# Will this change to a Trainium2 kernel pass its check?

The kernel runs 4 model parts in a row (aimv2, gmlpb, mamba370, rnnt) on the 8 cores of one Trainium2 chip. It is written with Tile and Bass and kept as a source tree under src/, which a build step joins into one file. The check builds it, runs it in the instruction-level simulator with the race detector on, and compares the outputs with a reference. The source before the change passes.

## The change

~~~diff
--- a/src/aimv2/attention.py
+++ b/src/aimv2/attention.py
@@ -59,7 +59,7 @@
                 qkv_weight(k, WEIGHTS[i], w[WEIGHTS[i]])
         k.stream.issue("wo0")
         k.core = nc.sync.partition_id()
-        k.stream.issue("up2")
+        k.stream.issue("up1")
         k.pool.hold(nc.tensor, ready)
         k.pool.hold(nc.scalar, ready)
         k.pool.hold(nc.vector, ready)
@@ -83,41 +83,37 @@
                     at = [int(n) for n in name[len(kind):].split("_")]
                     (attend.turned if kind == "T" and len(at) == 2 else steps[kind])(*at)
         pid = nc.gpsimd.partition_id()
+        run(FRONT)
+        permuted = permute(k)
         rows = vectors.load(k, vector_lane, pid)
-        run(FRONT)
         s.need(nc.gpsimd, "SQ7")
         k.pool.hold(nc.gpsimd)
         consts.rest(k)
         k.pool.hold(nc.gpsimd)
-        permute(k, range(4, 8))
-        permuted = k.pool.n
         s.need(nc.gpsimd, "SC9")
         own = own_rows(k, own_lane, pid)
         run(frames())
         turn, banks = Turn(k), [k.bank[b] for b in range(5) if b != attend.bank["P8"]]
         s.need(nc.tensor, "X9_2", "C9_0")
-        k.pool.hold(nc.tensor, permuted)
         vector_lane.hold(nc.tensor, rows)
         spread = vectors.spread_out(k, k.bank[5], vectors.spread(k, k.bank[5]))
-        turn.tiles(banks, 4)
+        k.pool.hold(nc.tensor, permuted)
+        turned = turn.tiles(banks, 0)
         k.pe.hold(nc.sync)
-        k.stream.issue("gate3")
-        s.need(nc.gpsimd, "V9", "q2")
-        permute(k, range(4))
-        left = k.pool.n
-        vector_lane.hold(nc.gpsimd, rows)
-        turned = [turn.copy(nc.vector, k.dve) for _ in range(4)]
+        k.stream.issue("gate2")
+        turned = turn.tiles(banks, 4)
         k.act.hold(nc.tensor, spread)
         s.need(nc.tensor, "PD1", "PD2", "CN2")
         columns = vectors.turn(k, k.bank[5:7])
         warm(k, k.bank[7], 5)
-        finished(k, ["wp0", "wp1", "prow"], (k.pool, left), (vector_lane, rows))
-        finished(k, "wposT", turned[-1])
+        finished(k, ["wp0", "wp1"], (k.pool, permuted))
+        finished(k, "prow", (vector_lane, rows))
+        finished(k, "wposT", *turned)
         finished(k, "send1a", s.at["PD1"])
         finished(k, "send1b", s.at["PD2"])
         finished(k, ["rows", "cols", "urows", "ucols"], (vector_lane, rows), (k.dve, columns))
         finished(k, ["brows", "blhs", "spread", "h0"], (vector_lane, rows), (k.act, spread))
         finished(k, ["xo_0", "xo_1"], (own_lane, own))
-        finished(k, [f"bank{b}" for b in range(8)], (k.pe, k.pe.n), turned[-1], (k.dve, columns), (k.act, spread))
+        finished(k, [f"bank{b}" for b in range(8)], (k.pe, k.pe.n), *turned, (k.dve, columns), (k.act, spread))
         behind(k)
 
--- a/src/aimv2/dense.py
+++ b/src/aimv2/dense.py
@@ -7,14 +7,13 @@
 from src.common.section import behind as ending, finished, section
 from src.gmlpb import dense_in, offset
 from src.gmlpb.loads import constants
-from src.gmlpb.position import Turn
 from src.mamba370 import weights
-EARLY = 3
+EARLY = 4
 ISSUE = {1: "down01", 2: "win1", 4: "win2", 5: "down10"}
 def dense(k):
     nc = k.nc
     with section(k, "aimv2_dense"):
-        own, turn = Own(k), Turn(k)
+        own = Own(k)
         sums = Steps(k)
         for h in (1, 0):
             for c in range(4):
@@ -31,7 +30,6 @@
         k.stream.issue("wpg")
         ready = [own.last_turn(k.bank[6])]
         own.root()
-        turn.tiles(k.bank[4:6], 0)
         for lane, c in ready:
             lane.hold(nc.tensor, c)
         gate_up.ahead(k, 0, (k.bank[0], k.bank[1]))
@@ -39,8 +37,6 @@
         gate_up.ahead(k, 1, (k.bank[2], k.bank[3]))
         k.stream.take(nc.vector)
         nc.scalar.preload_act_table_set(SILU)
-        for _ in range(2):
-            copied = turn.copy(nc.scalar, k.act)
         def behind(g):
             if g in ISSUE:
                 k.stream.issue(ISSUE[g])
@@ -51,7 +47,6 @@
         ready = gate_up.gate_up(k, ready, behind)
         nc.scalar.preload_act_table_set(LN_EXP)
         k.act(nc.scalar.activation(k["hf"][:], k["spread"][:, vectors.A_LOG], ACT.Exp))
-        copied[0].hold(nc.tensor, copied[1])
         k.dve.hold(nc.tensor, ready[-2])
         weights.tap_diagonals(k)
         pieces = [(k.bank[6], slice(0, 384)), (k.bank[4], slice(384, 512))]
@@ -81,19 +76,14 @@
         for lane, c in added:
             lane.hold(nc.tensor, c)
         counts = dense_in.first_half(k, banks)
-        k.act.hold(nc.tensor, done[1])
-        turn.tiles(seconds[0:2], 2)
         pairs = (k.bank[6], k.bank[4]), seconds[0:2]
         sums = gate_up.later(k, 0, pairs[0])
         k.pe.hold(nc.sync, sums[1])
         k.stream.issue("wout1")
         gelued = list(dense_in.gelu_first(k, counts, banks))
-        for _ in range(2):
-            turned = turn.copy(nc.vector, k.dve)
-        turned[0].hold(nc.tensor, turned[1])
+        k.act.hold(nc.tensor, done[1])
         gate_up.later(k, 1, pairs[1], 0, EARLY)
         end = gate_up.later_out(k, 0, pairs[0], sums)
-        finished(k, "wposT", turned)
         for b, c in zip((0, 3, 1, 2), [done[2], *gelued]):
             finished(k, f"bank{b}", (k.act, c))
         finished(k, ["bank4", "bank6", "hid"], (k.dve, end))
--- a/src/gmlpb/plan.py
+++ b/src/gmlpb/plan.py
@@ -1,8 +1,8 @@
-from src.common.arena import CONST, EXTRA, RECV
+from src.common.arena import CONST, EXTRA, RECV, RING, SLOT
 from src.common.arena import WORK as W
 from src.common.dims import ABC, BF16, CORES, F32
 from src.gmlpb.config import DIM, HALF, OURS, RUN, RUNS, T, TILES
-WPP = [W + 12352, W + 13888, W + 16640, W + 18176, *(EXTRA + 1536 * i for i in range(4))]
+WPP = [*(RING + 13 * SLOT + 1536 * i for i in range(4)), *(EXTRA + 1536 * i for i in range(4))]
 PLAN = {
     **{f"wpp{i}": (WPP[i], [ABC, RUNS, CORES * RUN], BF16) for i in range(8)},
     "y1": (W + 15552, [ABC, DIM], BF16),
--- a/src/gmlpb/position.py
+++ b/src/gmlpb/position.py
@@ -1,8 +1,8 @@
 from src.common.dims import ABC, BF16
 from src.gmlpb.config import RUN, RUNS
-def permute(k, tiles):
+def permute(k):
     g, copy = k.nc.gpsimd, k.nc.gpsimd.tensor_copy
-    for t in tiles:
+    for t in range(8):
         name = f"wp{t // 4}"
         k.stream.ready(g, name)
         src, out = k[name][:, t % 4, :], k[f"wpp{t}"][:].rearrange("p q (c t) -> p q c t", t=RUN)
@@ -10,21 +10,22 @@
         copy(out[:, :, :, 0:10], src[:, 0:480].rearrange("p (i c j) -> p j c i", i=10, c=8))
         copy(out[:, 0:4, :, 10], src[:, 480:512].rearrange("p (c r) -> p r c", c=8))
         copy(out[:, 4:6, :, 10], last[:, :, 0:2].rearrange("p c r -> p r c"))
-        k.pool(copy(out[:, :, :, 11:16], last[:, :, 2:32].rearrange("p c (t q) -> p q c t", q=RUNS)))
+        c = k.pool(copy(out[:, :, :, 11:16], last[:, :, 2:32].rearrange("p c (t q) -> p q c t", q=RUNS)))
+    return c
 class Turn:
     def __init__(self, k):
-        self.k, self.open = k, []
+        self.k, self.at = k, []
     def tiles(self, banks, first):
-        k = self.k
-        for t, bank in enumerate(banks, first):
+        k, nc = self.k, self.k.nc
+        for i, bank in enumerate(banks):
+            t = first + i
+            if len(self.at) >= len(banks):
+                lane, c = self.at[-len(banks)]
+                lane.hold(nc.tensor, c)
             ps = bank[:].bitcast(BF16)[:, 0:RUNS * ABC].rearrange("p (q t) -> p q t", q=RUNS)
             for q in range(RUNS):
-                last = k.nc.tensor.transpose(ps[:, q], k[f"wpp{t}"][:, q, :], k["ident"][0:ABC, 0:ABC])
-            self.open.append((t, ps, k.pe(last)))
-    def copy(self, engine, lane):
-        k = self.k
-        t, ps, count = self.open.pop(0)
-        k.pe.hold(engine, count)
-        copy = engine.copy if engine is k.nc.scalar else engine.tensor_copy
-        return lane, lane(copy(k["wposT"][:, :, ABC * t:ABC * t + ABC], ps))
+                last = nc.tensor.transpose(ps[:, q], k[f"wpp{t}"][:, q, :], k["ident"][0:ABC, 0:ABC])
+            k.pe.hold(nc.vector, k.pe(last))
+            self.at.append((k.dve, k.dve(nc.vector.tensor_copy(k["wposT"][:, :, ABC * t:ABC * t + ABC], ps))))
+        return self.at[-1:]
 
~~~

## Review

The change moves the permute and Turn work of the position weights, and moves wpp0 to wpp3 into the stream ring. How is the attention section ordered before the change?

~~~text
$ cat -n src/aimv2/attention.py | sed -n '1,80p'
1	from src.aimv2.attend import Attend
2	from src.aimv2.config import TILES
3	from src.aimv2.loads import gain, own_rows, qkv_weight, x_tile
4	from src.aimv2.norm import Norm
5	from src.aimv2.qkv import Heads
6	from src.common import consts, vectors
7	from src.common.dims import LN_EXP
8	from src.common.lanes import Steps
9	from src.common.pe import warm
10	from src.common.section import behind, finished, section
11	from src.gmlpb.position import Turn, permute
12	WEIGHTS = {1: "k", 2: "q", 3: "v"}
13	FRONT = ("SQ0", "SQ1", "RT0", "SC0", "RT1", "T0", "SC1", "T1", "D0", "SQ2", "Wk", "D1", "RT2", "SC2", "k0a", "SQ3", "T2", "Wq", "RT3", "Ek0a",
14	         "D2", "q0a", "SC3", "SQ5", "T3", "Eq0a", "SQ4", "D3", "RT4", "SQ6", "SC4", "k0b", "SC5", "Ek0b", "T4", "SQ7", "q0b", "SQ8", "D4", "T5",
15	         "Eq0b", "RT6", "SC6", "D5", "SC7", "T6", "V0", "D6", "SQ9", "T7", "V1", "RT8", "D7", "SC8", "V2", "SC9", "T8", "D8", "V3", "T9", "k1", "D9",
16	         "Ek1", "EV0", "M0_0", "R0_0", "k2", "Ek2", "M0_1", "R0_1", "M0_2", "R0_2", "G0", "M1_0", "R1_0", "M1_1", "R1_1")
17	BEHIND = {0: ("V4", "V5"), 1: ("V6", "V7", "V8", "V9"), 2: ("q1",), 5: ("q2",), 6: ("CP0",), 10: ("CP1",)}
18	ACT_FIRST = {7: ("CN0",)}
19	ACT_AMONG = {2: ("EV1", "EV2"), 3: ("Eq1",), 6: ("Eq2",)}
20	DVE_EARLY = {7: ("PD0",)}
21	DVE_LAST = {5: ("CL0",), 9: ("CL1",)}
22	def frames():
23	    out = []
24	    for f in range(TILES + 1):
25	        here, before, last = f < TILES, f >= 1, f >= 2
26	        out += ACT_FIRST.get(f, ())
27	        if here and f > 1:
28	            out += [f"{step}{f}_{j}" for j in range(2) for step in "MR"]
29	        out += DVE_EARLY.get(f, ())
30	        if before:
31	            out += [f"X{f - 1}_0", *ACT_AMONG.get(f, ())]
32	        if last:
33	            out += [f"T{f - 2}_0", f"C{f - 2}_0", f"T{f - 2}_1"]
34	        if before:
35	            out += [f"X{f - 1}_1", f"X{f - 1}_2"]
36	        if last:
37	            out.append(f"C{f - 2}_1")
38	        if here and f:
39	            out += [f"M{f}_2", f"R{f}_2", f"G{f}"]
40	        out += DVE_LAST.get(f, ())
41	        if f >= 3:
42	            out.append(f"P{f - 3}")
43	        out += BEHIND.get(f, ())
44	    return out + ["CN1", "CL2", "T9_0", "C9_0", "T9_1", "C9_1", "PD1", "P8", "CP2", "CN2", "P9", "PD2"]
45	def attention(k):
46	    nc = k.nc
47	    with section(k, "aimv2_attention"):
48	        s = Steps(k)
49	        norm, attend = Norm(k, s), Attend(k, s, range(5))
50	        heads = Heads(k, s)
51	        nc.scalar.preload_act_table_set(LN_EXP)
52	        ready = consts.first(k)
53	        ga, w, own_lane, vector_lane = k.io[TILES], dict(zip("kqv", k.io[TILES + 1:TILES + 4])), k.io[TILES + 4], k.io[TILES + 5]
54	        for i in range(TILES):
55	            x_tile(k, i)
56	            if i == 0:
57	                gain(k, ga)
58	            if i in WEIGHTS:
59	                qkv_weight(k, WEIGHTS[i], w[WEIGHTS[i]])
60	        k.stream.issue("wo0")
61	        k.core = nc.sync.partition_id()
62	        k.stream.issue("up2")
63	        k.pool.hold(nc.tensor, ready)
64	        k.pool.hold(nc.scalar, ready)
65	        k.pool.hold(nc.vector, ready)
66	        warm(k, k.bank[7], 8)
67	        ga.hold(nc.gpsimd)
68	        s.mark("ga", k.pool, nc.gpsimd.tensor_copy(k["ga"][:], k["garows"][:]))
69	        heads.scale("v", w["v"], nc.gpsimd, k.pool)
70	        steps = {"SQ": norm.square, "RT": norm.root, "SC": norm.scale, "D": norm.drain, "V": heads.values, "EV": heads.values_out,
71	                 "M": attend.scores, "R": attend.reduce, "G": attend.gather, "X": attend.weights, "T": norm.turn, "C": attend.copy, "P": attend.product,
72	                 "CL": attend.close, "CP": attend.spread, "CN": attend.spread_out, "PD": attend.place}
73	        def run(names):
74	            for name in names:
75	                if name in ("Wk", "Wq"):
76	                    heads.scale(name[1], w[name[1]], nc.vector, k.dve)
77	                elif name[0] in "kq":
78	                    heads.project(name)
79	                elif name[0:2] in ("Ek", "Eq"):
80	                    heads.project_out(name[1:])
~~~

The lines showed the set-up and FRONT order, with k.stream.issue at 60 for wo0 and at 62 for up2. The section's end is next: where do the permute, the turns, the finished calls and behind stand?

~~~text
$ cat -n src/aimv2/attention.py | sed -n '80,125p'
80	                    heads.project_out(name[1:])
81	                else:
82	                    kind = name.rstrip("0123456789_")
83	                    at = [int(n) for n in name[len(kind):].split("_")]
84	                    (attend.turned if kind == "T" and len(at) == 2 else steps[kind])(*at)
85	        pid = nc.gpsimd.partition_id()
86	        rows = vectors.load(k, vector_lane, pid)
87	        run(FRONT)
88	        s.need(nc.gpsimd, "SQ7")
89	        k.pool.hold(nc.gpsimd)
90	        consts.rest(k)
91	        k.pool.hold(nc.gpsimd)
92	        permute(k, range(4, 8))
93	        permuted = k.pool.n
94	        s.need(nc.gpsimd, "SC9")
95	        own = own_rows(k, own_lane, pid)
96	        run(frames())
97	        turn, banks = Turn(k), [k.bank[b] for b in range(5) if b != attend.bank["P8"]]
98	        s.need(nc.tensor, "X9_2", "C9_0")
99	        k.pool.hold(nc.tensor, permuted)
100	        vector_lane.hold(nc.tensor, rows)
101	        spread = vectors.spread_out(k, k.bank[5], vectors.spread(k, k.bank[5]))
102	        turn.tiles(banks, 4)
103	        k.pe.hold(nc.sync)
104	        k.stream.issue("gate3")
105	        s.need(nc.gpsimd, "V9", "q2")
106	        permute(k, range(4))
107	        left = k.pool.n
108	        vector_lane.hold(nc.gpsimd, rows)
109	        turned = [turn.copy(nc.vector, k.dve) for _ in range(4)]
110	        k.act.hold(nc.tensor, spread)
111	        s.need(nc.tensor, "PD1", "PD2", "CN2")
112	        columns = vectors.turn(k, k.bank[5:7])
113	        warm(k, k.bank[7], 5)
114	        finished(k, ["wp0", "wp1", "prow"], (k.pool, left), (vector_lane, rows))
115	        finished(k, "wposT", turned[-1])
116	        finished(k, "send1a", s.at["PD1"])
117	        finished(k, "send1b", s.at["PD2"])
118	        finished(k, ["rows", "cols", "urows", "ucols"], (vector_lane, rows), (k.dve, columns))
119	        finished(k, ["brows", "blhs", "spread", "h0"], (vector_lane, rows), (k.act, spread))
120	        finished(k, ["xo_0", "xo_1"], (own_lane, own))
121	        finished(k, [f"bank{b}" for b in range(8)], (k.pe, k.pe.n), turned[-1], (k.dve, columns), (k.act, spread))
122	        behind(k)
~~~

The ring's own constants are not yet printed. Which source lines define or use RING, SLOT and EXTRA?

~~~text
$ grep -rnE '\b(RING|SLOT|EXTRA|SLOTS)\b' src
src/main.py:25:    k.stream = Stream(k, schedule.LOADS, schedule.SLOT)
src/aimv2/plan.py:2:from src.common.arena import CONST, EXTRA, RECV
src/aimv2/plan.py:24:    "send1b": (EXTRA + 6144, [128, 8, D], BF16),
src/schedule.py:16:SLOT = [*range(14), 1,
src/common/arena.py:8:RING = 86 * KB
src/common/arena.py:9:SLOT = 8 * KB
src/common/arena.py:10:SLOTS = 14
src/common/arena.py:11:EXTRA = RING + SLOT * SLOTS
src/common/stream.py:1:from src.common.arena import RING, SLOT, SLOTS
src/common/stream.py:7:        self.lane = [Lane(k.tc, f"slot{s}") for s in range(SLOTS + 1)]
src/common/stream.py:24:        return self.k.place(name, RING + SLOT * s, shape)
src/gmlpb/plan.py:1:from src.common.arena import CONST, EXTRA, RECV
src/gmlpb/plan.py:5:WPP = [W + 12352, W + 13888, W + 16640, W + 18176, *(EXTRA + 1536 * i for i in range(4))]
src/mamba370/plan.py:1:from src.common.arena import CONST, EXTRA, RECV
src/mamba370/plan.py:35:    "send5_0": (EXTRA + 6144, [128, CORES, AB], BF16),
src/mamba370/plan.py:36:    "send5_1": (EXTRA + 7168, [128, CORES, AB], BF16),
~~~

The grep showed RING at 86 KB, SLOT 8 KB and 14 slots, so slot 13 is the one the new WPP line uses. Which loads take slot 13 and in what order does schedule.py give the loads?

~~~text
$ cat -n src/schedule.py | sed -n '1,60p'
1	from src.aimv2 import loads as aimv2_loads
2	from src.aimv2.attention import attention
3	from src.aimv2.dense import dense
4	from src.common import exchange, outputs
5	from src.gmlpb import loads as gmlpb_loads
6	from src.gmlpb.config import RUN
7	from src.gmlpb.dense_out import dense_out
8	from src.gmlpb.spatial import spatial
9	from src.mamba370 import loads as mamba_loads
10	from src.mamba370.sequence import sequence
11	from src.rnnt.last import last
12	from src.rnnt import loads as rnnt_loads
13	LOADS = [*gmlpb_loads.POSITION, *aimv2_loads.FIRST, *mamba_loads.W_IN, *aimv2_loads.DOWN[0],
14	         *gmlpb_loads.W_IN, gmlpb_loads.W_OUT[0], aimv2_loads.DOWN[1][0], gmlpb_loads.W_OUT[1], aimv2_loads.DOWN[1][1], mamba_loads.W_OUT[2], aimv2_loads.DOWN[1][2],
15	         *mamba_loads.W_OUT[:2], *rnnt_loads.GATES[2:], *rnnt_loads.GATES[:2], *rnnt_loads.DENSE]
16	SLOT = [*range(14), 1,
17	        0, 2, 3,
18	        4, 5, 6,
19	        7, 0, 2, 14,
20	        8, 10, 9,
21	        0, 11, 13, 12,
22	        2, 7, 1, 14,
23	        10, 3, 13, 12, 0]
24	def run(k):
25	    attention(k)
26	    turn = "R e S t -> S e R t"
27	    exchange.send(k, (k["recv1a"][:], k["send1a"][:], turn), (k["recv1b"][:], k["send1b"][:], turn))
28	    dense(k)
29	    exchange.send(k, (k["recv2"][:], k["gvn"][:].rearrange("p (s f) -> p s f", s=8), f"R (t q) S f -> S (R t) q f;t={RUN}"))
30	    spatial(k)
31	    exchange.send(k, *[(k[f"recv3_{q}"][:], k[f"send3_{q}"][:], "R f S t -> S f R t") for q in range(2)])
32	    dense_out(k)
33	    exchange.send(k, (k["recv4"][:], k["send4"][:], "R p q l -> S p R q l"))
34	    arrived = k.nc.gpsimd.tensor_copy(k["ghalf"][0:1, 0:1], k["recv4"][0:1, 0, 0, 0:1])
35	    early = outputs.gather_early(k, arrived)
36	    sequence(k)
37	    exchange.send(k, *[(k[f"recv5_{f}"][:], k[f"send5_{f}"][:], "R p S l -> S p R l") for f in range(2)])
38	    arrived = k.nc.gpsimd.tensor_copy(k["ghalf"][0:1, 1:2], k["recv5_1"][0:1, 0, 0:1])
39	    with k.tc.issue_after(arrived.ins):
40	        exchange.send(k, *[(k[f"recvb_{i}"][:], k[f"sendb_{i}"][:], "R p S q l -> S p R q l") for i in range(2)])
41	    outputs.store_early(k, *early)
42	    last(k)
43	    outputs.late(k, arrived)
~~~

The grep showed the old WPP line at plan.py line 5. Which other tiles of the gmlpb plan lie in the same work bytes and which tiles are declared here?

~~~text
$ cat -n src/gmlpb/plan.py | sed -n '1,50p'
1	from src.common.arena import CONST, EXTRA, RECV
2	from src.common.arena import WORK as W
3	from src.common.dims import ABC, BF16, CORES, F32
4	from src.gmlpb.config import DIM, HALF, OURS, RUN, RUNS, T, TILES
5	WPP = [W + 12352, W + 13888, W + 16640, W + 18176, *(EXTRA + 1536 * i for i in range(4))]
6	PLAN = {
7	    **{f"wpp{i}": (WPP[i], [ABC, RUNS, CORES * RUN], BF16) for i in range(8)},
8	    "y1": (W + 15552, [ABC, DIM], BF16),
9	    "wposT": (W + 20480, [128, RUNS, T], BF16),
10	    "goff": (W + 29696, [128, 2, T], BF16),
11	    "wsum": (CONST + 4448, [ABC, CORES], F32),
12	    "wdiag": (W + 62720, [ABC + 1, CORES, ABC], BF16),
13	    "brow": (W + 47872, [128, HALF], BF16),
14	    "gxn": (W + 50976, [ABC, DIM], BF16),
15	    "ghT": (W + 52000, [128, 4, ABC], BF16),
16	    "gstats": (W + 52768, [ABC, 32], F32),
17	    "gv": (W + 52896, [ABC, HALF], BF16),
18	    "send3_0": (W + 52896, [128, CORES, ABC], BF16),
19	    "send3_1": (W + 54432, [128, CORES, ABC], BF16),
20	    "prod": (W + 55968, [128, TILES, ABC], BF16),
21	    "gvn": (W + 59040, [ABC, HALF], BF16),
22	    "uT": (W + 62112, [128, TILES, ABC], BF16),
23	    "recv2": (RECV + 2560, [128, RUNS, OURS], BF16),
24	    "recv3_0": (RECV + 5632, [128, CORES, ABC], BF16),
25	    "recv3_1": (RECV + 7168, [128, CORES, ABC], BF16),
26	}
~~~

The grep showed send1b at EXTRA + 6144 in the aimv2 plan. Where do the remaining aimv2 tiles lie?

~~~text
$ cat -n src/aimv2/plan.py | sed -n '1,70p'
1	from src.aimv2.config import DIM, T, TILES
2	from src.common.arena import CONST, EXTRA, RECV
3	from src.common.arena import WORK as W
4	from src.common.dims import ABC, BF16, D, F32, OWN
5	XN, NP, NT = 4, 3, 3
6	PLAN = {
7	    "hT": (W, [128, 8, T], BF16),
8	    "wqkv": (W + 20480, [128, 3, 8, 128], BF16),
9	    "qT": (W + 26624, [128, T], BF16),
10	    "kT": (W + 29184, [128, T], BF16),
11	    "v": (W + 31744, [128, 10, 128], BF16),
12	    "garows": (W + 34400, [128, 8], BF16),
13	    "ga": (W + 34400 + 256, [128, 8], F32),
14	    "stats1": (W + 34688, [128, 2, 16], F32),
15	    "junk": (W + 34816, [128, DIM], BF16),
16	    "squares": (W + 31744, [128, DIM], BF16),
17	    **{f"xn{i}": (W + 36864 + 2048 * i, [128, DIM], BF16) for i in range(XN)},
18	    **{f"xt{i}": (W + 45056 + 2048 * i, [128, DIM], BF16) for i in range(TILES)},
19	    **{f"p{i}": (W + 36864 + 2560 * i, [128, T], BF16) for i in range(NP)},
20	    **{f"pT{i}": (W + 45056 + 2560 * i, [128, TILES, 128], BF16) for i in range(NT)},
21	    "diag": (W + 52736, [128, 4, 128], BF16),
22	    "rb": (W + 53760, [128, 512], F32),
23	    "send1a": (RECV + 14848, [128, 8, ABC], BF16),
24	    "send1b": (EXTRA + 6144, [128, 8, D], BF16),
25	    "mx": (CONST + 5216, [128, 10, 4], F32),
26	    "nm": (CONST + 5376, [128, 10], F32),
27	    "rinv": (CONST + 5440, [128, 10], F32),
28	    "sums": (CONST + 4480, [128, 10, 4], F32),
29	    "recv1a": (RECV, [128, 8, ABC], BF16),
30	    "recv1b": (RECV + 1536, [128, 8, D], BF16),
31	    "x1_0": (W, [ABC, DIM], F32),
32	    "x1_1": (W + 4096, [128, 512], F32),
33	    "h2_0": (W + 6144, [ABC, DIM], BF16),
34	    "h2_1": (W + 8192, [128, 512], BF16),
35	    "h2T": (W + 9216, [128, 8, OWN], BF16),
36	    "y0_0": (W + 12352, [ABC, DIM], BF16),
37	    "y0_1": (W + 14400, [128, 512], BF16),
38	    "stats2": (W + 15424, [128, 16], F32),
39	    "hid": (W + 32768, [128, 22, OWN], BF16),
40	    "sg0": (W + 39808, [128, 3, OWN], BF16),
41	    "sg1": (W + 40768, [128, 3, OWN], BF16),
42	    "x1p": (W + 39808, [ABC, 512], F32),
43	    "dth": (W + 6144, [128, 5, D], BF16),
44	    "dpart": (W + 39808, [128, 5, D], F32),
45	    "xo_0": (W + 59136, [ABC, DIM], BF16),
46	    "xo_1": (W + 61184, [128, 512], BF16),
47	}
~~~

plan.py and the diff showed wpp0 to wpp3 moving to RING + 13 * SLOT. Which loads come in which order in aimv2, as FIRST is built?

~~~text
$ grep -rnE '^(POSITION|FIRST|DOWN|W_IN|W_OUT|GATES|DENSE)|wo0|up2|up1|gate2|gate3|wp0|wp1|slice|\[\(|^    \(' src/aimv2/loads.py
3:ALL = slice(None)
5:    return lambda k: [(ALL, k.ins[name][k0:k1, lo:lo + n].rearrange("(k p) n -> p k n", p=128))]
7:    return lambda k: [((ALL, i), k.ins[f"aimv2_w_{m}"][:, lo:lo + n].rearrange("(k p) n -> p k n", p=128)) for i, m in enumerate(("gate", "up"))]
9:    return lambda k: [((ALL, slice(0, cnt)), k.ins["aimv2_w_down"][1024 * j:1024 * j + 128 * cnt, 512 * n:512 * n + 512].rearrange("(k p) n -> p k n", p=128))]
10:FIRST = [(f"wo{j}", [128, 4, 1024], _cols("aimv2_w_o", 0, 1024, 512 * j, 512 * j + 512)) for j in range(2)]
12:    FIRST += [(f"{m}{_j}", [128, 8, 512], _cols(f"aimv2_w_{m}", 512 * _j, 512)) for m in ("gate", "up")]
13:FIRST += [("gu5", [128, 2, 8, 256], _two(2560, 256))]
14:DOWN = [[(f"down{n}{j}", [128, 8, 512], _down(n, j, cnt)) for j, cnt in enumerate((8, 8, 6))] for n in range(2)]
~~~

Slot 13 seems to be up4's, after the attention loads. The section machinery decides the tile lifetimes: what do section, finished and behind do?

~~~text
$ cat -n src/common/section.py | sed -n '1,80p'
1	from contextlib import contextmanager
2	@contextmanager
3	def section(k, name):
4	    for lane in k.lanes:
5	        lane.restart()
6	    k.stream.restart()
7	    k.used, k.early, done = {}, {}, {}
8	    with k.tc.tile_critical(name=name, done=done):
9	        yield
10	        ends = [(lane, lane.n) for lane in k.lanes if lane.n and lane not in k.loose]
11	        for tensor_name, tensor in k.used.items():
12	            for lane, count in k.early.get(tensor_name, ends):
13	                done.setdefault((lane.sem, count), []).append(tensor[:])
14	        for lane in k.lanes:
15	            if lane.n:
16	                done.setdefault((lane.sem, lane.n), [])
17	    k.used = None
18	def finished(k, names, *at):
19	    last = {}
20	    for lane, count in at:
21	        last[lane] = max(count, last.get(lane, 0))
22	    at = tuple(last.items())
23	    for n in [names] if isinstance(names, str) else names:
24	        k.early[n] = at
25	def behind(k):
26	    t = k["scrap"]
27	    k.dve(k.nc.vector.memset(t[0:1, 0:1], 0.0))
28	    k.act(k.nc.scalar.copy(t[32:33, 0:1], k["eps"][32:33, :]))
29	    if k.pool.n:
30	        k.pool.hold(k.nc.gpsimd)
31	        k.pool(k.nc.gpsimd.memset(t[64:65, 0:1], 0.0))
~~~

Hazards so far: (a) bytes of slot 13, (b) pool count permuted now lies before consts.rest, (c) the later vectors.load, (d) Turn's banks and wposT. What do load, spread, spread_out and turn of vectors.py read, write and wait for?

~~~text
$ cat -n src/common/vectors.py | sed -n '1,80p'
1	import concourse.bass as bass
2	from src.common.arena import CONST, RECV
3	from src.common.dims import BF16, F32, SEQ
4	from src.common.pe import flip, flip_out
5	FIRST = {"gmlpb_g_a0": 0, "gmlpb_b_a0": 4, "mamba370_g_a": 8, "mamba370_g_o": 16, "taps": 32, "rnnt_g_m": 48, "rnnt_b_m": 52, "rnnt_b_mup": 56,
6	         "rnnt_b_in": 72, "rnnt_b_o": 84, "aimv2_g_m": 88, "own_g_o": 96}
7	ROWS = 98
8	DT_BIAS, A_LOG, SKIP, B_S = slice(0, 4), slice(4, 8), slice(8, 10), slice(10, 202)
9	PLAN = {
10	    "rows": (CONST + 3488, [ROWS, 128], BF16),
11	    "cols": (CONST + 768, [128, ROWS], F32),
12	    "urows": (CONST + 4032, [14, 128], BF16),
13	    "ucols": (CONST + 4384, [128, 14], F32),
14	    "brows": (RECV + 10240, [65, 202], BF16),
15	    "blhs": (RECV + 10752, [65, 128], BF16),
16	    "spread": (CONST + 4672, [128, 202], BF16),
17	    "prow": (RECV + 8704, [128, 768], BF16),
18	    "hf": (CONST + 4352, [128, 4], F32),
19	    "h0": (CONST + 1664, [SEQ, 512], BF16),
20	    "ghalf": (CONST + 4640, [128, 4], F32),
21	}
22	def column(k, name, n):
23	    return k["cols"][:, FIRST[name]:FIRST[name] + n]
24	def load(k, lane, pid):
25	    nc, ins, rows = k.nc, k.ins, k["rows"]
26	    start = nc.gpsimd.dma_start
27	    for name, at, cols in (("brows", slice(0, 65), slice(0, 202)), ("blhs", slice(0, 65), slice(0, 128))):
28	        c = k.pool(nc.gpsimd.memset(k[name][at, cols], 0.0))
29	    k.pool.hold(nc.gpsimd, c)
30	    for row, cols in ((0, slice(0, 128)), (32, slice(0, 64)), (64, slice(64, 128))):
31	        k.pool(nc.gpsimd.memset(k["blhs"][row:row + 1, cols], 1.0))
32	    for name, lo in FIRST.items():
33	        if name == "own_g_o":
34	            lane.dma(start(out=rows[lo:lo + 2, :], in_=ins["mamba370_g_o"][bass.ds(pid * 256, 256)].rearrange("(k p) -> k p", p=128)))
35	        elif name != "taps":
36	            src = ins[name].rearrange("(k p) -> k p", p=128)
37	            lane.dma(start(out=rows[lo:lo + src.shape[0], :], in_=src))
38	    taps, lo = ins["mamba370_taps"], FIRST["taps"]
39	    for f in range(2):
40	        lane.dma(start(out=rows[lo + 4 * f:lo + 4 * f + 4, :], in_=taps[:, bass.ds(pid * 256 + 128 * f, 128)]))
41	        lane.dma(start(out=rows[lo + 8 + 4 * f:lo + 12 + 4 * f, :], in_=taps[:, 2048 + 128 * f:2176 + 128 * f]))
42	    b_in = ins["gmlpb_b_in0"][0:1536]
43	    lane.dma(start(out=k["urows"][0:8, :], in_=b_in.rearrange("(c f) -> c f", f=192)[:, 0:128]))
44	    lane.dma(start(out=k["urows"][8:12, :].rearrange("j (h f) -> j h f", h=2), in_=b_in.rearrange("(j h f) -> j h f", h=2, f=192)[:, :, 128:192]))
45	    g, b = (ins[f"gmlpb_{n}_s0"][bass.ds(pid * 192, 192)] for n in "gb")
46	    lane.dma(start(out=k["urows"][12:13, :], in_=g[0:128].unsqueeze(0)))
47	    for i in range(2):
48	        lane.dma(start(out=k["urows"][13:14, 64 * i:64 * i + 64], in_=g[128:192].unsqueeze(0)))
49	    lane.dma(start(out=k["brows"][0:1, B_S], in_=b.unsqueeze(0)))
50	    lane.dma(start(out=k["prow"][96:97, :], in_=ins["gmlpb_b_pos0"].rearrange("t o -> o t")))
51	    for n, cols in (("dt_bias", DT_BIAS), ("a_log", A_LOG)):
52	        lane.dma(start(out=k["brows"][0:1, cols], in_=ins[f"mamba370_{n}"].unsqueeze(0)))
53	    for i in range(2):
54	        lane.dma(start(out=k["brows"][32 + 32 * i:33 + 32 * i, SKIP], in_=ins["mamba370_skip"].rearrange("(f i) -> i f", i=2)[i:i + 1], allow_slow_non_contiguous=True))
55	    lane.dma(start(out=k["h0"][:], in_=ins["rnnt_h0"]))
56	    return lane.n
57	def spread(k, bank):
58	    return k.pe(k.nc.tensor.matmul(bank[:, 0:202], k["blhs"][:], k["brows"][:], start=True, stop=True))
59	def spread_out(k, bank, count):
60	    k.pe.hold(k.nc.scalar, count)
61	    k.act.hold(k.nc.scalar, k.act(k.nc.scalar.copy(k["spread"][:], bank[:, 0:202])))
62	    return k.act(k.nc.scalar.copy(k["spread"][96:97, B_S], k["ones"][96:97, 0:1].to_broadcast([1, 192])))
63	def turn(k, banks):
64	    view, c = flip(k, banks[0], k["rows"], ROWS, 1)
65	    flip_out(k, k["cols"][:].unsqueeze(1), view, c)
66	    view, c = flip(k, banks[1], k["urows"], 14, 1)
67	    return flip_out(k, k["ucols"][:].unsqueeze(1), view, c)
~~~

vectors.load has pool memsets of blhs at lines 28 and 31 which now stand after permute, so the count permuted no longer covers them; spread reads blhs on the tensor queue. Where in src does the lane of the pool engine get a hold, so that later waits on the pool count are seen?

~~~text
$ grep -rnE 'pool\.hold|pool\.n' src
src/aimv2/dense.py:64:        k.pool.hold(nc.tensor, diagonal)
src/aimv2/attention.py:63:        k.pool.hold(nc.tensor, ready)
src/aimv2/attention.py:64:        k.pool.hold(nc.scalar, ready)
src/aimv2/attention.py:65:        k.pool.hold(nc.vector, ready)
src/aimv2/attention.py:89:        k.pool.hold(nc.gpsimd)
src/aimv2/attention.py:91:        k.pool.hold(nc.gpsimd)
src/aimv2/attention.py:93:        permuted = k.pool.n
src/aimv2/attention.py:99:        k.pool.hold(nc.tensor, permuted)
src/aimv2/attention.py:107:        left = k.pool.n
src/common/section.py:29:    if k.pool.n:
src/common/section.py:30:        k.pool.hold(k.nc.gpsimd)
src/common/consts.py:19:    k.pool.hold(g, c)
src/common/consts.py:22:        k.pool.hold(g, c)
src/common/consts.py:26:    k.pool.hold(g, k.pool(g.memset(t, 1.0)))
src/common/consts.py:35:    k.pool.hold(g, k.pool(g.memset(t, 0.0)))
src/common/consts.py:37:        k.pool.hold(g, k.pool(g.affine_select(out=t, in_=t, compare_op=ALU.not_equal, fill=1.0, base=shift, pattern=[[-1, 4]], channel_multiplier=1)))
src/common/vectors.py:29:    k.pool.hold(nc.gpsimd, c)
src/rnnt/last.py:28:        k.pool.hold(nc.vector, padded)
~~~

The step files of attention, attend.py and qkv.py among them, could give the tensor queue another wait. Which frame steps of attend.py run on or wait for the pool?

~~~text
$ grep -rnE 'pool|gpsimd' src/aimv2/attend.py
(nothing)
~~~

attend.py names no pool use; qkv.py is another file behind FRONT. Which of its steps use the pool lane or the gpsimd queue?

~~~text
$ grep -rnE 'pool|gpsimd|need|mark|lane' src/aimv2/qkv.py
8:    def scale(self, w, lane, engine, mine):
10:        lane.hold(engine)
11:        s.need(engine, "ga")
17:        s.mark("W" + w, mine, last)
20:        s.need(nc.tensor, "W" + name[0], *[f"D{i}" for i in range(c0 // 128, (c0 + n) // 128)])
24:        s.mark(name, k.pe, last)
27:        s.need(nc.scalar, name)
28:        s.mark("E" + name, k.act, nc.scalar.mul(k[name[0] + "T"][:, c0:c0 + n], k.bank[BANK[name]][:, 0:n], SCALE if name[0] == "q" else 1.0))
32:        s.need(nc.tensor, "Wv", f"D{i}")
37:        s.mark(f"V{i}", k.pe, last)
40:        s.need(nc.scalar, f"V{r0 + cnt - 1}")
41:        s.mark(f"EV{g}", k.act, nc.scalar.copy(k["v"][:, r0:r0 + cnt, :], k.bank[VBANK[g]][:, 0:128 * cnt].rearrange("p (r e) -> p r e", e=128)))
~~~

In qkv.py scale takes its engine as an argument; the other waits shown are on nc.tensor and nc.scalar. Does the wait on permuted, now an earlier pool count, leave the blhs memsets unordered with spread's matmul?

## Verdict

1. The change runs permute before vectors.load and consts.rest, puts wpp0 to wpp3 in slot 13, does all the turns in attention and sets EARLY to 4.
2. Slot 13: schedule.py gives it first to load index 13; attention now issues only up to gate2, and plan.py shows no other aimv2 or gmlpb tile there. The section's default ends likely order wpp0 to wpp3 before the later load.
3. wposT overlays wqkv, qT and kT. The transposes follow those matmuls on the tensor queue, and the vector copies wait for the transposes, so this likely holds.
4. The heaviest risk is blhs. vectors.py lines 28 and 31 write it with pool memsets; line 58 reads it in spread's matmul. Before, permuted was taken after load, consts.rest and permute, and attention.py line 99 held the tensor queue on it before spread. Now permuted is the count of permute, before these memsets, and its hold also stands after spread. attend.py has no pool use and qkv.py's pool work is the scale of v, ahead of load.
5. What remains is the wait on vector_lane. Its DMA starts follow the line 31 memsets without a pool hold; line 29 covers only line 28. A DMA start likely does not wait for them. The detector's rule was not seen. Result: data race on blhs.

Forecast: data race.

## The check

~~~text
tile_stack_aimv2_gmlpb_mamba370_rnnt.py: 51 modules, 2266 lines
E   concourse.bass_interp.WorkerRaceCondition: Worker process crashed during simulation: 1 (exit code 1), 2 (exit code 1), 3 (exit code 1), 4 (exit code 1), 5 (exit code 1), 6 (exit code 1), 7 (exit code 1), 8 (exit code 1)
E   Worker 1 raised bass_rust.RaceCondition: Single-core race (core 0)
E   READ(timed_kernel/blhs_562) without proper synchronization with prior op WRITE(timed_kernel/blhs_562) which is Pool instruction #53, but this READ is only synchronized with Pool instructions through #52.
E   Prior Instruction I-565 :  PL Memset wait:S[pool]>=14 out=[dt.bfloat16@timed_kernel/blhs_562_set:[[128, 1], [1, 128]]] mode=Const constant=16256  update:S[pool]++1 layer=timed_kernel
E   Current Instruction I-1233 :  PE Matmult wait:S[io15]>=432 out=[dt.float32@bank5_set:[[512, 128], [1, 202]]] in=[dt.bfloat16@timed_kernel/brows_560_set:[[202, 65], [1, 202]], dt.bfloat16@timed_kernel/blhs_562_set:[[128, 65], [1, 128]]] start_tensor_calc=True stop_tensor_calc=True tile_size=(128, 128) tile_position=(0, 0)  update:S[pe]++1 layer=timed_kernel
E   Prior WRITE AP: PhysicalAccessPattern(ap=[[128, 1], [1, 128]], offset=0, dtype=dt.bfloat16, dynamic_ap_info=None, memref='timed_kernel/blhs_562', memsetref='timed_kernel/blhs_562_set', shape_register=None, bass_ap=None)
E   Current READ AP: PhysicalAccessPattern(ap=[[128, 65], [1, 128]], offset=0, dtype=dt.bfloat16, dynamic_ap_info=None, memref='timed_kernel/blhs_562', memsetref='timed_kernel/blhs_562_set', shape_register=None, bass_ap=None)
E   Shadow view of prior WRITE:311
E   Shadow view of current READ:309
E   Prior Instruction Traceback:
E     File "test_sim_stack_aimv2_gmlpb_mamba370_rnnt.py", line 1161, in test_tile_stack_aimv2_gmlpb_mamba370_rnnt
E       _rtest()
E     File "test_sim_stack_aimv2_gmlpb_mamba370_rnnt.py", line 867, in test_tile_stack_aimv2_gmlpb_mamba370_rnnt
E       _ret = tile_stack_aimv2_gmlpb_mamba370_rnnt_kernel(tc, ins, outs)
E     File "src/main.py:26, in tile_stack_aimv2_gmlpb_mamba370_rnnt_kernel
E       schedule__run(k)
E     File "src/schedule.py:25, in schedule__run
E       aimv2_attention__attention(k)
E     File "src/aimv2/attention.py:88, in aimv2_attention__attention
E       rows = common_vectors__load(k, vector_lane, pid)
E     File "src/common/vectors.py:31, in common_vectors__load
E       k.pool(nc.gpsimd.memset(k["blhs"][row:row + 1, cols], 1.0))
E   Current Instruction Traceback:
E     File "test_sim_stack_aimv2_gmlpb_mamba370_rnnt.py", line 1161, in test_tile_stack_aimv2_gmlpb_mamba370_rnnt
E       _rtest()
E     File "test_sim_stack_aimv2_gmlpb_mamba370_rnnt.py", line 867, in test_tile_stack_aimv2_gmlpb_mamba370_rnnt
E       _ret = tile_stack_aimv2_gmlpb_mamba370_rnnt_kernel(tc, ins, outs)
E     File "src/main.py:26, in tile_stack_aimv2_gmlpb_mamba370_rnnt_kernel
E       schedule__run(k)
E     File "src/schedule.py:25, in schedule__run
E       aimv2_attention__attention(k)
E     File "src/aimv2/attention.py:99, in aimv2_attention__attention
E       spread = common_vectors__spread_out(k, k.bank[5], common_vectors__spread(k, k.bank[5]))
E     File "src/common/vectors.py:58, in common_vectors__spread
E       return k.pe(k.nc.tensor.matmul(bank[:, 0:202], k["blhs"][:], k["brows"][:], start=True, stop=True))
E   caused by RuntimeError: in instruction I-1233: OpDebugInfo(OpDebugInfoData { op_name: None, tensorizer_id: None, filename: Some("tile_stack_aimv2_gmlpb_mamba370_rnnt.py"), lineno: Some(388), bass_funcname: Some("common_vectors__spread"), kernel_name: Some("test_tile_stack_aimv2_gmlpb_mamba370_rnnt:timed_kernel"), 
E   (The other workers' errors are in this exception's `raised`, and on stderr.)
1 failed
~~~

## Finding the cause

The check answered yes: the matmul of vectors.py line 58 read blhs unordered after the memset of line 31. Does a tensor wait on the pool count taken right after vectors.load order the two, and does anything else fail behind it?

The message names a read of blhs by the PE matmul of vectors.py line 58 that is synchronized with Pool only through #52, while the memset of line 31 is Pool #53. The matmul waits for io15, the vector lane. Line 31's memsets increment the pool lane, but vectors.load has no pool hold after them, so its DMA completions do not prove all of them. Before the change, permuted was taken after vectors.load and the tensor queue waited for it before spread. The change takes permuted from permute, which now runs before vectors.load, and moves its hold behind spread. Both alterations in attention.py removed the order. A count taken after vectors.load, held before spread, covers the memsets and also the earlier permute copies that the transposes read.

~~~diff
--- a/src/aimv2/attention.py
+++ b/src/aimv2/attention.py
@@ -86,6 +86,7 @@
         run(FRONT)
         permuted = permute(k)
         rows = vectors.load(k, vector_lane, pid)
+        filled = k.pool.n
         s.need(nc.gpsimd, "SQ7")
         k.pool.hold(nc.gpsimd)
         consts.rest(k)
@@ -95,9 +96,9 @@
         run(frames())
         turn, banks = Turn(k), [k.bank[b] for b in range(5) if b != attend.bank["P8"]]
         s.need(nc.tensor, "X9_2", "C9_0")
+        k.pool.hold(nc.tensor, filled)
         vector_lane.hold(nc.tensor, rows)
         spread = vectors.spread_out(k, k.bank[5], vectors.spread(k, k.bank[5]))
-        k.pool.hold(nc.tensor, permuted)
         turned = turn.tiles(banks, 0)
         k.pe.hold(nc.sync)
         k.stream.issue("gate2")
~~~

The race on blhs should be gone, since the tensor queue waits for the pool count after the three memsets. The check likely passes; the part seen least is dense.py, where the waits on the turned tiles were removed, and a race there would be a second cause.

~~~text
tile_stack_aimv2_gmlpb_mamba370_rnnt.py: 51 modules, 2267 lines
Relative error of output 0 in the simulator: 3.613e-03
Relative error of output 1 in the simulator: 5.555e-03
Relative error of output 2 in the simulator: 7.398e-03
Relative error of output 3 in the simulator: 8.639e-03
1 passed
~~~

The fix was run again with one part left out at a time (lines of the changed kernel):
- src/aimv2/attention.py:89: needed; without it: E   NameError: name 'filled' is not defined
- src/aimv2/attention.py:98: needed; without it: E   concourse.bass_interp.WorkerRaceCondition: Worker process crashed during simulation: 1 (exit code 1), 2 (exit code 1), 3 (exit code 1), 4 (exit code 1), 5 (exit code 1), 6 (exit code 1), 7 (exit c
- src/aimv2/attention.py:100: not needed, the check passes without it.

What is left of the fix, which passes:

~~~diff
--- a/src/aimv2/attention.py
+++ b/src/aimv2/attention.py
@@ -86,6 +86,7 @@
         run(FRONT)
         permuted = permute(k)
         rows = vectors.load(k, vector_lane, pid)
+        filled = k.pool.n
         s.need(nc.gpsimd, "SQ7")
         k.pool.hold(nc.gpsimd)
         consts.rest(k)
@@ -95,6 +96,7 @@
         run(frames())
         turn, banks = Turn(k), [k.bank[b] for b in range(5) if b != attend.bank["P8"]]
         s.need(nc.tensor, "X9_2", "C9_0")
+        k.pool.hold(nc.tensor, filled)
         vector_lane.hold(nc.tensor, rows)
         spread = vectors.spread_out(k, k.bank[5], vectors.spread(k, k.bank[5]))
         k.pool.hold(nc.tensor, permuted)
~~~

## Why

In src/aimv2/attention.py the change took permuted from permute, which now ran before vectors.load, and moved the tensor queue's hold on it behind spread. The matmul of vectors.py line 58 then waited for io15, but for no pool count that covers the memsets of blhs at line 31. The check stopped with RaceCondition: the read was synchronized with Pool through #52, the prior write was #53. With filled, the pool count taken after vectors.load, held on the tensor queue before spread, the kernel passed; without that hold it ended in WorkerRaceCondition. No run tests the count and the place of the hold apart. In the source before the change and in the version that passed, the tensor queue waited before spread for a pool count taken after the blhs memsets; the changed kernel lacked this wait and raced.

Read before the verdict: src/aimv2/attention.py:1-80, src/aimv2/attention.py:80-125, src/schedule.py:1-60, src/gmlpb/plan.py:1-50, src/aimv2/plan.py:1-70, src/common/section.py:1-80, src/common/vectors.py:1-80.
